# Will this change to a Trainium2 kernel pass its check?

The kernel runs 3 model parts in a row (fnetl, yuan, dsdec) on the 8 cores of one Trainium2 chip. It is written with Tile and Bass and kept as a source tree under src/, which a build step joins into one file. The check builds it, runs it in the instruction-level simulator with the race detector on, and compares the outputs with a reference. The source before the change passes.

## The change

~~~diff
--- a/src/dsdec/stage_cache.py
+++ b/src/dsdec/stage_cache.py
@@ -42,11 +42,11 @@
         m3, cos = a["M3"][:64, 0:64], a["TURN3"][:64, 0:1]
         dve.tick(nc.vector.scalar_tensor_tensor(m3, a["CB"][:64, IDENT : IDENT + 64], cos, a["M3"][:64, 64:128], ALU.mult, ALU.add))
         jobs = [(a["WUKT"][:, h, :], [a["WUK"][:, k, 128 * h : 128 * h + 128] for k in range(KC)], 128) for h in range(2)]
-        turn_tiles(kit, range(7), jobs + sequence_jobs(kit, 2), size=16.2)
+        turn_tiles(kit, range(7), jobs + sequence_jobs(kit, 0) + sequence_jobs(kit, 2), size=16.2)
         s.last()
-        s.ends(pe, *a.get("WUK", "LAT2", "ROT2", "CB"))
-        s.ends(act, *a.get("WUKT", "LATT2", "ROTT2"))
-        s.ends(dve, *a.get("WUKT", "LATT2", "ROTT2", "QP", "M3", "TURN3"))
+        s.ends(pe, *a.get("WUK", "LAT0", "ROT0", "LAT2", "ROT2", "CB"))
+        s.ends(act, *a.get("WUKT", "LATT0", "ROTT0", "LATT2", "ROTT2"))
+        s.ends(dve, *a.get("WUKT", "LATT0", "ROTT0", "LATT2", "ROTT2", "QP", "M3", "TURN3"))
         s.ends_all(pe, act, dve)
 def sequence_jobs(kit, b):
     a, jobs = kit.arena, []
--- a/src/fnetl/stage_norm.py
+++ b/src/fnetl/stage_norm.py
@@ -26,7 +26,7 @@
         pe.hold(nc.scalar, pe.tick(ins))
         act.tick(nc.scalar.copy(a["Y0R"][:ROWS, :], rows))
         kit.fill(s, 4, 13)
-        kit.stream.feed(until="ROT0", after=(pe, pe.n))
+        kit.stream.feed(until="UP1:0", after=(pe, pe.n))
         kit.fill(s, 4, 13)
         s.ends(act, a["Y0R"])
         s.last()
--- a/src/schedule.py
+++ b/src/schedule.py
@@ -21,8 +21,8 @@
 def run(tc, ins, outs):
     kit = Kit(tc, ins, outs)
     kit.stream.plan(
-        fnetl_loads.plan(kit), yuan_loads.plan(kit), dsdec_loads.sequence(kit, 1), dsdec_loads.sequence(kit, 0),
-        yuan_loads.gate_up(kit, 1), yuan_loads.down(kit), dsdec_loads.sequence(kit, 2), dsdec_loads.plan(kit),
+        fnetl_loads.plan(kit), yuan_loads.plan(kit), dsdec_loads.sequence(kit, 1), yuan_loads.gate_up(kit, 1),
+        yuan_loads.down(kit), dsdec_loads.sequence(kit, 0), dsdec_loads.sequence(kit, 2), dsdec_loads.plan(kit),
     )
     fnetl(kit)
     yuan(kit)
@@ -56,7 +56,6 @@
         stage_cache.turn(kit, 1, fill=10)
         yuan_norm.run(kit)
         exchange.start(*halves(kit, "H2T"), gather(a["LNR"][:, 80:120], a["RATE"][:]))
-        stage_cache.turn(kit, 0)
         exchange.arrive(block=True)
     yuan_ffn.first(kit)
     send(to_root(a["Y0R"][:80, :], a["Y0G"][:], lambda r: a["Y0G"][:, r, :]))
--- a/src/yuan/stage_ffn.py
+++ b/src/yuan/stage_ffn.py
@@ -9,22 +9,24 @@
     count, up_from = FT[m][1], 64 if FT[m][1] <= 64 else 0
     gate, up = (kit.arena.bank(bank, T) for bank in BANKS[m % 4])
     return gate[:count, :], up[up_from : up_from + count, :]
-def products(kit, m, half):
-    a, (first, count) = kit.arena, FT[m]
-    got = a[f"IN{half}"][:].rearrange("p r (k t) -> p r k t", k=KD // 2)
-    for k in range(KD // 2):
-        for out, name in zip(outputs(kit, m), ("GATE", "UP")):
-            ins = kit.nc.tensor.matmul(
-                out, a[f"{name}{half}"][:, k, first : first + count], got[:, :, k, :],
-                start=half == 0 and k == 0, stop=half == 1 and k == KD // 2 - 1,
-            )
+def products(kit, m, *quarters):
+    a, (first, count), per = kit.arena, FT[m], KD // 4
+    for quarter in quarters:
+        half, at = quarter // 2, per * (quarter % 2)
+        got = a[f"IN{half}"][:].rearrange("p r (k t) -> p r k t", k=KD // 2)
+        for k in range(at, at + per):
+            for out, name in zip(outputs(kit, m), ("GATE", "UP")):
+                ins = kit.nc.tensor.matmul(
+                    out, a[f"{name}{half}"][:, k, first : first + count], got[:, :, k, :],
+                    start=quarter == 0 and k == 0, stop=quarter == 3 and k == at + per - 1,
+                )
     return ins
 def first(kit):
     pe = kit.pe
     with kit.section("yuan_ffn_first") as s:
-        kit.stream.feed(until="UP1:1", after=(kit.pool, kit.pool.tick(kit.nc.gpsimd.nop())))
+        kit.pool.hold(kit.nc.sync, kit.pool.tick(kit.nc.gpsimd.nop()))
         for m in range(4):
-            ins = products(kit, m, 0)
+            ins = products(kit, m, 0, 1)
         pe.tick(ins)
         s.last()
         s.ends(pe, *kit.arena.get("IN0", "GATE0", "UP0"))
@@ -34,11 +36,14 @@
     with kit.section("yuan_ffn") as s:
         made = []
         kit.stream.feed(until="WO3")
+        for m in range(4):
+            products(kit, m, 2)
+        kit.stream.hold(nc.tensor, "GATE1:1", "UP1:1")
         for m, (_, count) in enumerate(FT):
             if m >= 4:
                 dve.hold(nc.tensor, made[m - 4])
-                products(kit, m, 0)
-            full = pe.tick(products(kit, m, 1))
+                products(kit, m, 0, 1, 2)
+            full = pe.tick(products(kit, m, 3))
             (gate, up), scaled, gated = outputs(kit, m), a["GT"][:count, m % 2], a["SG"][:count, m % 2, :]
             pe.hold(nc.vector, full)
             rate = a["RATE"][:count].rearrange("p r t -> p (r t)")
--- a/src/yuan/stage_norm.py
+++ b/src/yuan/stage_norm.py
@@ -9,7 +9,6 @@
         z, total = a["ZR"][:], a.bank(2, ROWS)
         for part in range(2):
             fold.start(kit, part, z)
-        kit.fill(s, 3, 35)
         full, scaled = [fold.receive(kit, s, part, part) for part in range(2)], []
         banks = [a.bank(part, 320).rearrange("p (m t) -> p m t", m=KZ) for part in range(2)]
         for part, bank in enumerate(banks):
@@ -28,6 +27,7 @@
             if part == 0:
                 kit.fill(s, 3, 4)
         pe.hold(nc.scalar, pe.tick(ins))
+        kit.fill(s, 3, 30)
         norm.inverse_rms(kit, total, ROWS, D)
         s.ends(act, a["LNR"])
         nc.scalar.preload_act_table(ACTF.Silu)
~~~

## Review

The diff reorders the load plan in src/schedule.py and drops the call of stage_cache.turn for sequence 0. Which calls in src/schedule.py surround those hunks, and in what order do the stages run?

~~~text
$ cat -n src/schedule.py | sed -n '1,80p'
1	from concourse import mybir
2	from src.common.exchange import gather, scatter, scatter_rows, scatter_tokens, to_root
3	from src.common.kit import Kit
4	from src.dsdec import config as dsdec_config
5	from src.dsdec import loads as dsdec_loads
6	from src.dsdec import stage_attend, stage_cache, stage_enter, stage_out, stage_queries
7	from src.dsdec import stage_ffn as dsdec_ffn
8	from src.dsdec import stage_finish as dsdec_finish
9	from src.fnetl import config as fnetl_config
10	from src.fnetl import loads as fnetl_loads
11	from src.fnetl import stage_ffn, stage_norm, stage_rows
12	from src.yuan import config as yuan_config
13	from src.yuan import loads as yuan_loads
14	from src.yuan import prepare, stage_attention, stage_finish
15	from src.yuan import stage_ffn as yuan_ffn
16	from src.yuan import stage_norm as yuan_norm
17	def spec():
18	    return {**fnetl_config.SPEC, **yuan_config.SPEC, **dsdec_config.SPEC}
19	def flat(t):
20	    return t[:].rearrange("p m t -> p (m t)")
21	def run(tc, ins, outs):
22	    kit = Kit(tc, ins, outs)
23	    kit.stream.plan(
24	        fnetl_loads.plan(kit), yuan_loads.plan(kit), dsdec_loads.sequence(kit, 1), dsdec_loads.sequence(kit, 0),
25	        yuan_loads.gate_up(kit, 1), yuan_loads.down(kit), dsdec_loads.sequence(kit, 2), dsdec_loads.plan(kit),
26	    )
27	    fnetl(kit)
28	    yuan(kit)
29	    dsdec(kit)
30	    assert not kit.stream.pending, kit.stream.pending[0].key
31	def halves(kit, name):
32	    return (gather(flat(kit.arena[f"{name}{part}"]), kit.arena[f"IN{part}"][:]) for part in range(2))
33	def scatter_parts(kit):
34	    return (scatter(kit.arena[f"OUT{part}"][:], kit.arena[f"SUM{part}"][:]) for part in range(2))
35	def rows_of(out):
36	    return out[:, :].rearrange("(r p) f -> p r f", r=8)
37	def store(kit, engine, *pairs):
38	    for _ in kit.exchange.on_root([engine.engine]):
39	        for out, rows in pairs:
40	            engine.dma_start(out, rows)
41	def fnetl(kit):
42	    a, exchange = kit.arena, kit.exchange
43	    stage_rows.run(kit, kit.nc.scalar.partition_id())
44	    exchange.send(*halves(kit, "X1B"))
45	    stage_ffn.run(kit)
46	    with exchange.over(*a.get("SUM0", "SUM1", "GZ", "RATEZ")):
47	        exchange.send(*scatter_parts(kit))
48	        prepare.turn_angles(kit, (4, 5))
49	        stage_norm.run(kit)
50	        exchange.send(gather(flat(a["ZR"]), a["GZ"][:]), gather(a["LNZ"][:, 40:80], a["RATEZ"][:]))
51	def yuan(kit):
52	    a, exchange, send = kit.arena, kit.exchange, kit.exchange.send
53	    with exchange.over(*a.get("SUM0", "SUM1", "IN0", "IN1", "RATE")):
54	        stage_attention.run(kit)
55	        send(*scatter_parts(kit))
56	        stage_cache.turn(kit, 1, fill=10)
57	        yuan_norm.run(kit)
58	        exchange.start(*halves(kit, "H2T"), gather(a["LNR"][:, 80:120], a["RATE"][:]))
59	        stage_cache.turn(kit, 0)
60	        exchange.arrive(block=True)
61	    yuan_ffn.first(kit)
62	    send(to_root(a["Y0R"][:80, :], a["Y0G"][:], lambda r: a["Y0G"][:, r, :]))
63	    store(kit, kit.nc.gpsimd, (rows_of(kit.outs[0]), a["Y0G"][:]))
64	    yuan_ffn.run(kit)
65	    last_rows = [gather(flat(a[f"P24{part}"]), a[f"GX{part}"][:]) for part in range(2)]
66	    rows = [scatter(a[f"OUT{part}"][:], a[f"IN{part}"][:]) for part in range(2)]
67	    send(*(x for pair in zip(last_rows, rows) for x in pair))
68	def dsdec(kit):
69	    nc, a, send = kit.nc, kit.arena, kit.exchange.send
70	    stage_cache.run(kit)
71	    stage_enter.run(kit)
72	    stage_queries.run(kit)
73	    send(scatter_tokens(a["QS"][:], a["GQ"][:]))
74	    stage_finish.run(kit, 0)
75	    kit.tc.no_sync_barrier()
76	    stage_attend.run(kit)
77	    send(*(scatter_rows(a["CTX"][32 * b : 32 * b + 16, :], a["GC"][8 * b : 8 * b + 8]) for b in range(3)))
78	    stage_finish.run(kit, 1)
79	    stage_out.run(kit)
80	    y1 = [a["Y1G"][64 * h : 64 * h + 40] for h in range(2)]
~~~

src/schedule.py lines 56-60 put turn(kit, 0) between exchange.start and arrive, and lines 64-70 run yuan_ffn.run before stage_cache.run. The diff moves sequence 0 into stage_cache.run. What tiles, sections and waits do turn, run and turn_tiles use in src/dsdec/stage_cache.py?

~~~text
$ cat -n src/dsdec/stage_cache.py | sed -n '1,75p'
1	from concourse import mybir
2	from src.common.constants import IDENT, TURN_D
3	from src.common.layout import cols
4	from src.dsdec.config import KC, TILES
5	ALU, BF = mybir.AluOpType, mybir.dt.bfloat16
6	FED_AFTER = 4
7	def turn_tiles(kit, banks, jobs, **fed):
8	    nc, a, pe = kit.nc, kit.arena, kit.pe
9	    left = []
10	    for n, (dst, tiles, rows) in enumerate(jobs):
11	        if n >= len(banks):
12	            line, count = left[n - len(banks)]
13	            line.hold(nc.tensor, count)
14	        width = 128 * len(tiles)
15	        out = a.bank(banks[n % len(banks)], width, rows=rows, dtype=BF)
16	        for j, tile in enumerate(tiles):
17	            ins = nc.tensor.transpose(out[:, 128 * j : 128 * j + 128], tile, a["CB"][:, :128])
18	        line, engine = (kit.dve, nc.vector) if n % 2 else (kit.act, nc.scalar)
19	        copy = nc.vector.tensor_copy if n % 2 else nc.scalar.copy
20	        pe.hold(engine, pe.tick(ins))
21	        if fed and n == FED_AFTER:
22	            kit.stream.feed(**fed, after=(pe, pe.n))
23	        left.append((line, line.tick(copy(dst, out))))
24	def turn(kit, b, fill=0, **fed):
25	    a, pe, act, dve = kit.arena, kit.pe, kit.act, kit.dve
26	    with kit.section(f"dsdec_turn{b}") as s:
27	        turn_tiles(kit, (4, 7, 5, 6), sequence_jobs(kit, b), **fed)
28	        if fill:
29	            kit.fill(s, 3, fill)
30	        s.last()
31	        s.ends(pe, *a.get(f"LAT{b}", f"ROT{b}", "CB"))
32	        s.ends(act, *a.get(f"LATT{b}", f"ROTT{b}"))
33	        s.ends(dve, *a.get(f"LATT{b}", f"ROTT{b}"))
34	        s.ends_all(pe, act, dve)
35	def run(kit):
36	    nc, a, pe, act, dve = kit.nc, kit.arena, kit.pe, kit.act, kit.dve
37	    with kit.section("dsdec_prepare") as s:
38	        nc.vector.memset(a["QP"][:], 0.0)
39	        turn = nc.vector.tensor_scalar_mul(a["M3"][:64, 64:128], a["CB"][:64, TURN_D : TURN_D + 64], a["TURN3"][:64, 1:2])
40	        dve.tick(turn)
41	        dve.chain()
42	        m3, cos = a["M3"][:64, 0:64], a["TURN3"][:64, 0:1]
43	        dve.tick(nc.vector.scalar_tensor_tensor(m3, a["CB"][:64, IDENT : IDENT + 64], cos, a["M3"][:64, 64:128], ALU.mult, ALU.add))
44	        jobs = [(a["WUKT"][:, h, :], [a["WUK"][:, k, 128 * h : 128 * h + 128] for k in range(KC)], 128) for h in range(2)]
45	        turn_tiles(kit, range(7), jobs + sequence_jobs(kit, 2), size=16.2)
46	        s.last()
47	        s.ends(pe, *a.get("WUK", "LAT2", "ROT2", "CB"))
48	        s.ends(act, *a.get("WUKT", "LATT2", "ROTT2"))
49	        s.ends(dve, *a.get("WUKT", "LATT2", "ROTT2", "QP", "M3", "TURN3"))
50	        s.ends_all(pe, act, dve)
51	def sequence_jobs(kit, b):
52	    a, jobs = kit.arena, []
53	    for k in range(KC):
54	        tiles = [a[f"LAT{b}"][:, t, cols(k)] for t in range(TILES)]
55	        jobs.append((a[f"LATT{b}"][:, k, :], tiles, 128))
56	    return jobs + [(a[f"ROTT{b}"][:64, :], [a[f"ROT{b}"][:, t, :] for t in range(TILES)], 64)]
~~~

src/dsdec/stage_cache.py lines 7-23 reuse a bank after the copy that emptied it, feed at job 4 (in run with size 16.2, line 45), and lines 46-50 end tiles; no printed line waits for a load of LAT0. Candidate hazards: an unwaited load, a feed that blocks, a tile ended wrongly. src/schedule.py imports Kit from src/common: how do plan, feed and hold of kit.stream work in src/common/stream.py?

~~~text
$ cat -n src/common/stream.py | sed -n '1,80p'
1	from collections import namedtuple
2	RING = 12
3	Load = namedtuple("Load", "key target dst src")
4	Ticket = namedtuple("Ticket", "section sem value")
5	def kilobytes(load):
6	    return load.dst.free_nbytes() / 1024
7	class Stream:
8	    def __init__(self, tc):
9	        self.nc = tc.nc
10	        self.sems = [tc.alloc_semaphore(f"stream_{i}") for i in range(RING)]
11	        self.counts = [0] * RING
12	        self.turn = 0
13	        self.section = None
14	        self.pending, self.tickets = [], {}
15	        self.side, self.side_count = tc.alloc_semaphore("stream_side"), 0
16	    def enter(self, section):
17	        self.section, self.counts, self.side_count = section, [0] * RING, 0
18	    def plan(self, *lists):
19	        for loads in lists:
20	            self.pending += loads
21	    def feed(self, size=None, *, until=None, after=None):
22	        if after:
23	            after[0].hold(self.nc.sync, after[1])
24	        if until:
25	            size = sum(map(kilobytes, self.pending[: 1 + max(i for i, x in enumerate(self.pending) if x.key == until)]))
26	        while self.pending and size >= kilobytes(self.pending[0]) - 0.01:
27	            load = self.pending.pop(0)
28	            size -= kilobytes(load)
29	            self.start(load)
30	    def aside(self, engine, loads):
31	        for load in loads:
32	            engine.dma_start(load.dst, load.src).then_inc(self.side, 16)
33	        self.side_count += 16 * len(loads)
34	        for load in loads:
35	            self.section.at(self.side, self.side_count, (load.target,))
36	            self.tickets[load.key] = [Ticket(self.section, self.side, self.side_count)]
37	    def start(self, load):
38	        engine = self.nc.sync
39	        i = self.turn % RING
40	        self.turn += 1
41	        if self.counts[i]:
42	            engine.wait_ge(self.sems[i], self.counts[i])
43	        engine.dma_start(load.dst, load.src).then_inc(self.sems[i], 16)
44	        self.counts[i] += 16
45	        self.section.at(self.sems[i], self.counts[i], (load.target,))
46	        self.tickets.setdefault(load.key, []).append(Ticket(self.section, self.sems[i], self.counts[i]))
47	    def hold(self, engine, *keys):
48	        for ticket in (t for key in keys for t in self.tickets[key]):
49	            if ticket.section is self.section:
50	                engine.wait_ge(ticket.sem, ticket.value)
~~~

src/common/stream.py lines 47-50 wait only for tickets of the current section, and line 45 ties each load of start to its target in that section. GATE1 and UP1 parts may thus be split between sections and their memory written sooner. Where are GATE1, UP1, LAT0, ROT0, LATT0 and the feeds named across src?

~~~text
$ grep -rnE 'GATE|UP[01{]|"UP"|LATT?[0{]|ROTT?[0{]|LAT|stream\.(feed|hold|enter|aside)|def (gate_up|sequence|down|plan)' src
src/common/section.py:10:        self.kit.stream.enter(self)
src/common/stream.py:18:    def plan(self, *lists):
src/common/constants.py:42:    kit.stream.aside(engine, loads + extra)
src/common/constants.py:44:    nc, dve, a, hold = kit.nc, kit.dve, kit.arena, kit.stream.hold
src/common/constants.py:53:    kit.stream.hold(nc.tensor, "VECR")
src/common/plan.py:70:    "GATE0": ("A", 0, (128, 8, 688), bf),
src/common/plan.py:71:    "UP0": ("A", 11008, (128, 8, 688), bf),
src/common/plan.py:72:    "GATE1": ("A", 22016, (128, 8, 688), bf),
src/common/plan.py:73:    "UP1": ("A", 33024, (128, 8, 688), bf),
src/common/plan.py:109:    "LATT0": ("B", 0, (128, 4, 1024), bf),
src/common/plan.py:110:    "LATT1": ("B", 8192, (128, 4, 1024), bf),
src/common/plan.py:111:    "LATT2": ("B", 16384, (128, 4, 1024), bf),
src/common/plan.py:112:    "ROTT0": ("B", 24576, (128, 1024), bf),
src/common/plan.py:117:    "LAT0": ("F", 0, (128, 8, 512), bf),
src/common/plan.py:118:    "LAT1": ("F", 8192, (128, 8, 512), bf),
src/common/plan.py:119:    "LAT2": ("F", 16384, (128, 8, 512), bf),
src/common/plan.py:120:    "ROT0": ("F", 24576, (128, 8, 64), bf),
src/fnetl/stage_rows.py:14:        kit.stream.feed(until="WU1:1")
src/fnetl/stage_ffn.py:47:def down(kit, s, filled, folds):
src/fnetl/stage_ffn.py:50:    kit.stream.hold(nc.tensor, "WD1:0", "WD1:1")
src/fnetl/stage_ffn.py:86:        kit.stream.feed(until="CSN", after=(pe, 3))
src/fnetl/dft.py:7:    nc, a, pe, act, dve, hold = kit.nc, kit.arena, kit.pe, kit.act, kit.dve, kit.stream.hold
src/fnetl/loads.py:4:def plan(kit):
src/fnetl/stage_norm.py:29:        kit.stream.feed(until="ROT0", after=(pe, pe.n))
src/dsdec/config.py:1:B, D, HEADS, LATENT, TURNED, PAST = 24, 2048, 16, 512, 64, 1024
src/dsdec/config.py:4:KC = LATENT // 128
src/dsdec/config.py:10:HEAD_ROW = LATENT + TURNED
src/dsdec/stage_cache.py:22:            kit.stream.feed(**fed, after=(pe, pe.n))
src/dsdec/stage_cache.py:31:        s.ends(pe, *a.get(f"LAT{b}", f"ROT{b}", "CB"))
src/dsdec/stage_cache.py:32:        s.ends(act, *a.get(f"LATT{b}", f"ROTT{b}"))
src/dsdec/stage_cache.py:33:        s.ends(dve, *a.get(f"LATT{b}", f"ROTT{b}"))
src/dsdec/stage_cache.py:47:        s.ends(pe, *a.get("WUK", "LAT2", "ROT2", "CB"))
src/dsdec/stage_cache.py:48:        s.ends(act, *a.get("WUKT", "LATT2", "ROTT2"))
src/dsdec/stage_cache.py:49:        s.ends(dve, *a.get("WUKT", "LATT2", "ROTT2", "QP", "M3", "TURN3"))
src/dsdec/stage_cache.py:51:def sequence_jobs(kit, b):
src/dsdec/stage_cache.py:54:        tiles = [a[f"LAT{b}"][:, t, cols(k)] for t in range(TILES)]
src/dsdec/stage_cache.py:55:        jobs.append((a[f"LATT{b}"][:, k, :], tiles, 128))
src/dsdec/stage_cache.py:56:    return jobs + [(a[f"ROTT{b}"][:64, :], [a[f"ROT{b}"][:, t, :] for t in range(TILES)], 64)]
src/dsdec/stage_attend.py:29:            q, keys = (a["QP"][:, k, b, :], a[f"LATT{b}"][:, k, cols]) if k < KC else (a["QP"][:64, k, b, :], a[f"ROTT{b}"][:64, cols])
src/dsdec/stage_attend.py:88:                p, lat = prt[:, t, 32 * b : 32 * b + 32], a[f"LAT{b}"][:, t, :]
(72 lines in all)
~~~

The printed lines place GATE1 at A 22016, UP1 at A 33024, LATT0 at B 0 and LAT0 at F 0 in src/common/plan.py; the list was cut at 40 of 72 lines, so the yuan feeds were not shown. Which other tiles lie on those offsets of A, B and F in src/common/plan.py?

~~~text
$ cat -n src/common/plan.py | sed -n '1,80p'
1	from concourse import mybir
2	bf, f32 = mybir.dt.bfloat16, mybir.dt.float32
3	REGIONS = {
4	    "K": 7552,
5	    "A": 44032,
6	    "B": 32768,
7	    "C": 24576,
8	    "D": 16384,
9	    "F": 27648,
10	    "H": 12288,
11	    "OUT": 10240,
12	    "IN": 10240,
13	    "W1": 2560,
14	    "W2": 6144,
15	    "W6": 4864,
16	    "W7": 1280,
17	    "W8": 1280,
18	    "W9": 1664,
19	    "W11": 4096,
20	    "W12": 768,
21	    "W13": 2304,
22	}
23	PLACES = {
24	    "CB": ("K", 0, (128, 640), bf),
25	    "ONES_B": ("K", 1280, (128, 128), bf),
26	    "IDF": ("K", 1536, (128, 128), f32),
27	    "VECB": ("K", 2048, (128, 108), bf),
28	    "YGA": ("K", 2272, (128, 16), f32),
29	    "EPS": ("K", 2336, (128, 1), f32),
30	    "TURN3": ("K", 2368, (128, 2), bf),
31	    "COS2": ("K", 2400, (128, 320), bf),
32	    "SIN2": ("K", 3040, (128, 320), bf),
33	    "M3": ("K", 3680, (128, 128), bf),
34	    "STAT": ("K", 4064, (128, 64), f32),
35	    "LNR": ("K", 4320, (128, 160), f32),
36	    "GCR": ("K", 4960, (3, 512), bf),
37	    "QP": ("K", 5984, (128, 5, 3, 32), bf),
38	    "MASK": ("K", 7488, (128, 1), f32),
39	    "ZERO": ("K", 6976, (128, 256), bf),
40	    "X": ("A", 0, (128, 5, 1024), bf),
41	    "CD": ("A", 10240, (128, 8, 1024), bf),
42	    "SD": ("A", 26624, (128, 8, 1024), bf),
43	    "CT": ("C", 0, (128, 2, 640), bf),
44	    "X1R": ("C", 0, (128, 8, 80), f32),
45	    "CTT": ("C", 2560, (128, 5, 160), bf),
46	    "PT": ("C", 4160, (128, 8, 2, 80), bf),
47	    "XO": ("C", 6720, (128, 1024), bf),
48	    "TABF": ("C", 8768, (128, 512), f32),
49	    "VECR": ("C", 10816, (128, 128), bf),
50	    "CSN": ("C", 11584, (80, 2, 4, 64), bf),
51	    "Y0R": ("W11", 2048, (128, 1024), bf),
52	    "H1": ("C", 15360, (128, 4, 640), bf),
53	    "WU1": ("D", 0, (128, 8, 512), bf),
54	    "WD1": ("D", 8192, (128, 4, 1024), bf),
55	    "FOLD": ("H", 0, (128, 4, 256), bf),
56	    "VS": ("W1", 0, (128, 8, 80), f32),
57	    "CV": ("W2", 0, (128, 8, 80), f32),
58	    "SQ": ("W2", 2560, (128, 8, 80), bf),
59	    "X1B0": ("W2", 3840, (128, 4, 80), bf),
60	    "X1B1": ("W2", 4480, (128, 4, 80), bf),
61	    "VB": ("W7", 0, (128, 8, 80), bf),
62	    "Y0T": ("W8", 0, (128, 8, 80), bf),
63	    "Y0G": ("D", 0, (80, 8, 1024), bf),
64	    "SUM0": ("H", 2048, (128, 8, 320), bf),
65	    "SUM1": ("H", 7168, (128, 8, 320), bf),
66	    "OUT0": ("OUT", 0, (128, 8, 320), bf),
67	    "OUT1": ("OUT", 5120, (128, 8, 320), bf),
68	    "IN0": ("IN", 0, (128, 8, 320), bf),
69	    "IN1": ("IN", 5120, (128, 8, 320), bf),
70	    "GATE0": ("A", 0, (128, 8, 688), bf),
71	    "UP0": ("A", 11008, (128, 8, 688), bf),
72	    "GATE1": ("A", 22016, (128, 8, 688), bf),
73	    "UP1": ("A", 33024, (128, 8, 688), bf),
74	    "WQ": ("B", 0, (128, 16, 256), bf),
75	    "WK": ("B", 8192, (128, 16, 256), bf),
76	    "WV": ("B", 16384, (128, 16, 256), bf),
77	    "WO": ("B", 24576, (128, 2, 2048), bf),
78	    "WDN": ("C", 0, (128, 6, 2048), bf),
79	    "ZR": ("W12", 0, (128, 8, 40), bf),
80	    "LNZ": ("K", 4960, (128, 80), f32),
~~~

The grep pointed at src/common/section.py line 10, where a section enters the stream. How does the section order loads and ends of tiles?

~~~text
$ cat -n src/common/section.py | sed -n '1,75p'
1	class Section:
2	    def __init__(self, kit, name):
3	        self.kit, self.done = kit, {}
4	        self.guard = kit.tc.tile_critical(name=name, done=self.done)
5	    def __enter__(self):
6	        for line in self.kit.lines:
7	            line.n = 0
8	        self.kit.arena.touched.clear()
9	        self.kit.arena.used.clear()
10	        self.kit.stream.enter(self)
11	        self.guard.__enter__()
12	        return self
13	    def ends(self, line, *tensors):
14	        self.at(line.sem, line.n, tensors)
15	    def ends_all(self, *lines):
16	        for line in lines:
17	            self.ends(line, *(self.kit.arena.banks[i] for i in sorted(self.kit.arena.touched)))
18	    def at(self, sem, value, tensors):
19	        self.done.setdefault((sem, value), []).extend(t[:] for t in tensors)
20	    def last(self):
21	        for line in self.kit.lines:
22	            if line.n:
23	                line.chain()
24	                line.tick(line.engine.nop())
25	                self.at(line.sem, line.n, ())
26	    def __exit__(self, *exc):
27	        listed = {t.name for tensors in self.done.values() for t in tensors}
28	        missing = {name for name in self.kit.arena.used if self.kit.arena.placed[name].name not in listed}
29	        assert exc[0] or not missing, f"done= leaves out {sorted(missing)}: the section would drain"
30	        for line in self.kit.lines:
31	            assert exc[0] or not line.n or (line.sem, line.n) in self.done, "last() is missing"
32	        return self.guard.__exit__(*exc)
~~~

Lines 72-73 and 40-42 put GATE1 and UP1 over SD and CD in A, and lines 74 and 43 put WQ and CT at B 0 and C 0, before LATT0; section.py lines 13-25 list tiles per semaphore value. Continuing from the cut at line 80: which later tiles in src/common/plan.py lie on B 0-8191, F 0-8191 and F 24576, and what does A hold later?

~~~text
$ cat -n src/common/plan.py | sed -n '81,160p'
81	    "RATEZ": ("W9", 0, (128, 8, 40), f32),
82	    "CRS": ("W1", 0, (128, 2, 320), f32),
83	    "GZ": ("C", 2560, (128, 8, 320), bf),
84	    "GZC": ("C", 7680, (128, 8, 320), bf),
85	    "PTT": ("D", 0, (128, 2, 3, 320), bf),
86	    "V": ("D", 3840, (128, 3, 256), bf),
87	    "P": ("D", 5376, (128, 2, 3, 320), bf),
88	    "QK": ("D", 9216, (128, 4, 320), bf),
89	    "AB": ("D", 11776, (128, 2, 2, 320), bf),
90	    "MIX": ("D", 14336, (128, 2, 320), bf),
91	    "X2": ("W1", 0, (128, 16, 40), f32),
92	    "GT": ("W2", 0, (128, 2, 2, 320), bf),
93	    "RATE": ("W7", 0, (128, 8, 40), f32),
94	    "SQ2": ("W2", 2560, (128, 16, 40), bf),
95	    "H2T0": ("W2", 3840, (128, 8, 40), bf),
96	    "H2T1": ("W2", 4480, (128, 8, 40), bf),
97	    "HID": ("W6", 0, (128, 6, 320), bf),
98	    "SG": ("W9", 0, (128, 2, 320), bf),
99	    "Y1T0": ("W8", 0, (128, 8, 40), bf),
100	    "Y1T1": ("W8", 640, (128, 8, 40), bf),
101	    "Y1G": ("B", 0, (104, 8, 1024), bf),
102	    "Y1R0": ("W11", 0, (128, 1024), bf),
103	    "Y1R1": ("OUT", 8192, (128, 1024), bf),
104	    "XM": ("W11", 0, (128, 16, 24), bf),
105	    "P240": ("W7", 0, (128, 8, 24), bf),
106	    "P241": ("W7", 384, (128, 8, 24), bf),
107	    "WG3": ("A", 0, (128, 16, 684), bf),
108	    "WU3": ("A", 21888, (128, 16, 684), bf),
109	    "LATT0": ("B", 0, (128, 4, 1024), bf),
110	    "LATT1": ("B", 8192, (128, 4, 1024), bf),
111	    "LATT2": ("B", 16384, (128, 4, 1024), bf),
112	    "ROTT0": ("B", 24576, (128, 1024), bf),
113	    "ROTT1": ("B", 26624, (128, 1024), bf),
114	    "ROTT2": ("B", 28672, (128, 1024), bf),
115	    "WQ3": ("D", 0, (128, 16, 384), bf),
116	    "WKV": ("D", 12288, (128, 16, 72), bf),
117	    "LAT0": ("F", 0, (128, 8, 512), bf),
118	    "LAT1": ("F", 8192, (128, 8, 512), bf),
119	    "LAT2": ("F", 16384, (128, 8, 512), bf),
120	    "ROT0": ("F", 24576, (128, 8, 64), bf),
121	    "ROT1": ("F", 25600, (128, 8, 64), bf),
122	    "ROT2": ("F", 26624, (128, 8, 64), bf),
123	    "WUK": ("H", 0, (128, 4, 256), bf),
124	    "WUV": ("H", 2048, (128, 4, 256), bf),
125	    "WUKT": ("B", 30720, (128, 2, 512), bf),
126	    "WO3": ("H", 4096, (128, 2, 2048), bf),
127	    "GX0": ("W2", 0, (128, 8, 192), bf),
128	    "GX1": ("W2", 3072, (128, 8, 192), bf),
129	    "X3T": ("W12", 0, (128, 16, 24), bf),
130	    "GO": ("OUT", 0, (128, 8, 384), bf),
131	    "X4": ("W1", 0, (128, 16, 24), f32),
132	    "DR": ("W2", 0, (128, 576), f32),
133	    "SQ3": ("W2", 2560, (128, 16, 24), bf),
134	    "H3T": ("W2", 3840, (128, 16, 24), bf),
135	    "PR": ("W6", 0, (128, 1040), bf),
136	    "PRT": ("W6", 2080, (128, 9, 96), bf),
137	    "CTX": ("W6", 3808, (128, 512), bf),
138	    "OS": ("W7", 0, (128, 16, 24), bf),
139	    "Y2T": ("W8", 0, (128, 16, 24), bf),
140	    "SG3": ("W9", 0, (128, 6, 24), bf),
141	    "GT3": ("W2", 0, (128, 2, 6, 24), f32),
142	    "FS0": ("W9", 576, (128, 8, 24), bf),
143	    "FS1": ("W9", 960, (128, 8, 24), bf),
144	    "HID3": ("W9", 1344, (128, 6, 24), bf),
145	    "Y2R0": ("W11", 0, (128, 1024), bf),
146	    "Y2R1": ("W11", 2048, (128, 1024), bf),
147	    "QS": ("OUT", 0, (24, 1224), bf),
148	    "GQ": ("OUT", 2464, (24, 1224), bf),
149	    "KT": ("W13", 0, (128, 3), bf),
150	    "GC": ("OUT", 6144, (24, 2, 512), bf),
151	    "GCT": ("W13", 1152, (128, 2, 4, 24), bf),
152	    "QB": ("W13", 1920, (128, 4, 24), bf),
153	    "MX3": ("W13", 2112, (128, 2, 24), bf),
154	    "LNT": ("W13", 2208, (128, 5, 3), bf),
155	    "PD": ("W13", 2240, (128, 3), bf),
156	    "LNB": ("W13", 64, (3, 512), bf),
157	}
~~~

In src/common/plan.py lines 40-157, F holds just LAT and ROT tiles, so nothing there overlaps LAT0; GATE1 and UP1 at A 22016-44031 cover the end of CD and all of SD. Which parts does gate_up in src/yuan/loads.py queue?

~~~text
$ grep -rnE 'gate_up|GATE|UP\{|Load\(|\[.(CD|SD).\]|"CD"|"SD"|stream\.(feed|hold)|kit\.fill|yield|return \[|s\.last|def (arrive|start|fill|bank|__getitem__|chain|hold|tick)|no_sync_barrier|drain|tile_critical' src/yuan/loads.py
6:    return [
7:        Load("CSN", csn, csn[:, c], kit.ins[name][:, :].rearrange("(i p) e -> p i e", i=4))
15:    return out + gate_up(kit, 0)
16:def gate_up(kit, half):
17:    gate, up = (layout.load(kit, f"{place}{half}", name, 2, 8 * half) for place, name in (("GATE", "yuan_w_gate"), ("UP", "yuan_w_up")))
21:    out = [Load("WDN", wd, wd[:, k, :], src[128 * k : 128 * k + 128, :]) for k in range(5)]
22:    return out + [Load("WDN", wd, wd[at : at + HID - 640, 5, :], src[640:HID, :]) for at in (0, 64)]
~~~

src/yuan/loads.py line 17 builds two parts per half for GATE and UP; the lines that join them and the users of CD and SD were not shown. Line 15 already queues GATE0 and UP0 in A. Who reads CD and SD anywhere in src, and how does the arena place overlapping tiles and record banks?

~~~text
$ grep -rnE '\bSD\b|\bCD\b|\{[a-z]+\}D|for pair in zip\(gate|placed|touched|used\b|tile_critical|def (fill|bank|chain|hold|tick|load)\b|stream\.feed|yuan_ffn"|kit\.fill' src
src/common/section.py:4:        self.guard = kit.tc.tile_critical(name=name, done=self.done)
src/common/section.py:8:        self.kit.arena.touched.clear()
src/common/section.py:9:        self.kit.arena.used.clear()
src/common/section.py:17:            self.ends(line, *(self.kit.arena.banks[i] for i in sorted(self.kit.arena.touched)))
src/common/section.py:28:        missing = {name for name in self.kit.arena.used if self.kit.arena.placed[name].name not in listed}
src/common/kit.py:20:    def fill(self, s, bank, count):
src/common/arena.py:7:        self.nc, self.placed = nc, {}
src/common/arena.py:15:        self.touched = set()
src/common/arena.py:16:        self.used = set()
src/common/arena.py:19:        self.used.add(name)
src/common/arena.py:20:        if name not in self.placed:
src/common/arena.py:26:            self.placed[name] = self.nc.alloc_sbuf_tensor_at(name, list(shape), dtype, offset=self.start[region] + offset)
src/common/arena.py:27:        return self.placed[name]
src/common/arena.py:30:    def bank(self, i, cols, *, rows=128, at=0, dtype=mybir.dt.float32):
src/common/arena.py:31:        self.touched.add(i)
src/common/lines.py:6:    def tick(self, instruction):
src/common/lines.py:10:    def hold(self, engine, count=None):
src/common/lines.py:12:    def chain(self):
src/common/stream.py:47:    def hold(self, engine, *keys):
src/common/plan.py:41:    "CD": ("A", 10240, (128, 8, 1024), bf),
src/common/plan.py:42:    "SD": ("A", 26624, (128, 8, 1024), bf),
src/common/layout.py:4:def load(kit, place, name, pieces=1, first=0):
src/build.py:158:def load(name):
src/fnetl/stage_rows.py:14:        kit.stream.feed(until="WU1:1")
src/fnetl/stage_rows.py:20:        count, rate = norm.centered(kit, full, banks, [a.bank(6, 80), a.bank(7, 80)], vec(kit, "fnetl_g_a0"), lambda n: kit.fill(s, 1, n))
src/fnetl/stage_rows.py:28:        s.ends(pe, *a.get("CB", "CT", "CTT", "X", "XO", "CD", "SD", "PT", "VECR", "VB", "SQ", "ONES_B"))
src/fnetl/stage_ffn.py:85:        kit.fill(s, BIAS_BANK - 1, 22)
src/fnetl/stage_ffn.py:86:        kit.stream.feed(until="CSN", after=(pe, 3))
src/fnetl/dft.py:56:        for c, place in enumerate(("CD", "SD")):
src/fnetl/loads.py:13:        for place, name in (("CD", "fnetl_cos_d"), ("SD", "fnetl_sin_d")):
src/fnetl/stage_norm.py:14:        fill = lambda n: kit.fill(s, 3, n)
src/fnetl/stage_norm.py:28:        kit.fill(s, 4, 13)
src/fnetl/stage_norm.py:29:        kit.stream.feed(until="ROT0", after=(pe, pe.n))
src/fnetl/stage_norm.py:30:        kit.fill(s, 4, 13)
src/dsdec/stage_cache.py:22:            kit.stream.feed(**fed, after=(pe, pe.n))
src/dsdec/stage_cache.py:29:            kit.fill(s, 3, fill)
src/dsdec/stage_ffn.py:12:        kit.fill(s, 4, 27)
src/dsdec/stage_finish.py:7:        kit.fill(s, 4, 18)
src/dsdec/stage_attend.py:96:        placed = place_queries(kit, (0, 1))
src/dsdec/stage_attend.py:99:        for line, count in placed:
(49 lines in all)
~~~

CD and SD are named only in stage_rows.py, dft.py and loads.py of src/fnetl and in src/common/plan.py, so their reader stage_rows precedes fnetl stage_norm; arena.py line 26 places tensors at fixed offsets. Open: does layout.load split GATE1 by k, and what order does gate_up queue?

~~~text
$ grep -rnE 'pieces|\bgate\b.*\bup\b|for pair in|def fill|range\(count\)|range\(n\)|warm|ZERO|wait_ge|then_inc|key=|f"\{place\}|block\b.*:' src
src/schedule.py:67:    send(*(x for pair in zip(last_rows, rows) for x in pair))
src/common/kit.py:20:    def fill(self, s, bank, count):
src/common/kit.py:21:        nc, zero = self.nc, self.arena["ZERO"]
src/common/kit.py:22:        for _ in range(count):
src/common/lines.py:7:        instruction.then_inc(self.sem, 1)
src/common/lines.py:11:        engine.wait_ge(self.sem, self.n if count is None else count)
src/common/lines.py:13:        self.engine.wait_ge(self.sem, self.n)
src/common/stream.py:32:            engine.dma_start(load.dst, load.src).then_inc(self.side, 16)
src/common/stream.py:42:            engine.wait_ge(self.sems[i], self.counts[i])
src/common/stream.py:43:        engine.dma_start(load.dst, load.src).then_inc(self.sems[i], 16)
src/common/stream.py:50:                engine.wait_ge(ticket.sem, ticket.value)
src/common/constants.py:49:    nc.vector.memset(a["ZERO"][:], 0.0)
src/common/plan.py:39:    "ZERO": ("K", 6976, (128, 256), bf),
src/common/layout.py:2:def cols(block):
src/common/layout.py:4:def load(kit, place, name, pieces=1, first=0):
src/common/layout.py:7:    whole, step = src[:, :].rearrange("(k p) f -> p k f", p=128), blocks // pieces
src/common/layout.py:8:    keys = [f"{place}:{i}" for i in range(pieces)] if pieces > 1 else [place]
src/common/layout.py:14:    return [one for pair in zip(first, second) for one in pair]
src/common/fold.py:8:    nc, a, got = kit.nc, kit.arena, kit.arena[f"{place}{part}"]
src/common/exchange.py:50:    def arrive(self, *, block=False):
src/fnetl/stage_rows.py:30:        s.ends(dve, *a.get("IDF", "CB", "VECB", "YGA", "ONES_B", "EPS", "ZERO", "CTT", "PT", "VB", "VS", "CV", "LNR"))
src/fnetl/dft.py:58:                hold(nc.tensor, f"{place}{k}")
src/fnetl/loads.py:15:            out.append(Load(f"{place}{k}", a[place], a[place][:, k : k + 2, :], rows[:, k : k + 2, :]))
src/dsdec/stage_ffn.py:39:            gate, up, gated = a["GT3"][:rows, 0, blocks, :], a["GT3"][:rows, 1, blocks, :], a["SG3"][:rows, blocks, :]
src/dsdec/new_token.py:15:    pieces = ((slice(0, FIRST), first), (slice(FIRST, LATENT), rest[:, : LATENT - FIRST]))
src/dsdec/new_token.py:16:    for j, (at, piece) in enumerate(pieces):
src/dsdec/new_token.py:23:    for at, piece in pieces:
src/yuan/project.py:13:        by_block = a["GZC"][:].rearrange("p k (r t) -> p k r t", r=8)
src/yuan/stage_ffn.py:10:    gate, up = (kit.arena.bank(bank, T) for bank in BANKS[m % 4])
src/yuan/stage_ffn.py:11:    return gate[:count, :], up[up_from : up_from + count, :]
src/yuan/stage_ffn.py:42:            (gate, up), scaled, gated = outputs(kit, m), a["GT"][:count, m % 2], a["SG"][:count, m % 2, :]
src/yuan/loads.py:17:    gate, up = (layout.load(kit, f"{place}{half}", name, 2, 8 * half) for place, name in (("GATE", "yuan_w_gate"), ("UP", "yuan_w_up")))
src/yuan/loads.py:18:    return layout.paired(gate, up)
src/yuan/attend.py:60:                block = a["P"][:rows, self.head, i, TT[j][0] : TT[j][0] + cols]
src/yuan/attend.py:61:                ins = nc.tensor.transpose(flat[:cols, at : at + rows], block, a["CB"][:rows, :rows])
~~~

layout.py lines 7-14 build pieces with step in k, and loads.py line 18 pairs them; kit.fill's body was shown in part. In yuan_ffn_first nc.sync now waits on the pool semaphore with no DMA behind it. Where does the Tile library define tile_critical and clear its semaphores?

~~~text
$ grep -rnE 'def tile_critical|class .*Critical|critical.*(done|clear|sem)|done=|(sem_clear|clear_sem|semaphore_clear|range_clear)|(clear|reset)s? .*(semaphore|counter)' lib/concourse
(library or docs, not printed)
~~~

The grep pointed to lib/concourse/tile_rust.pyi line 849 for the definition of tile_critical. How does a section with done= handle an engine such as nc.sync whose last instruction is a bare wait: is that wait ordered before the semaphore's clear or reuse?

~~~text
$ cat -n lib/concourse/tile_rust.pyi | sed -n '846,922p'
(library or docs, not printed)
~~~

The stub at tile_rust.pyi lines 849-855 gave the signature of tile_critical and nothing on clears, so the ordering of the bare nc.sync wait stays open. The placement and bank turns were read; the bodies of exchange and src/yuan/stage_norm.py were not. Does the changed kernel pass the check?

## Verdict

1. The change loads GATE1:0 and UP1:0 in fnetl's stage_norm, moves their second pieces into yuan_ffn, and turns sequence 0 in dsdec_prepare.
2. Memory: plan.py 72-73 puts GATE1 and UP1 over CD and SD (41-42). Src names those two in stage_rows, dft and loads of fnetl, and stage_rows runs first (schedule.py 43); section.py 13-19 lists the release. F holds just LAT and ROT tiles; LATT0 replaces WQ at B 0 and Y1G is taken later (schedule.py 80).
3. Partial tiles: layout.py 7-14 splits and pairs the pieces. Quarter 2 reads k 0-3 of half 1, quarter 3 reads k 4-7 behind stream.hold on both second pieces, whose tickets belong to yuan_ffn (stream.py 46-50). The first pieces rely on Tile's order between sections, likely sound, not read.
4. Banks: jobs grow from 2+5=7 to 2+5+5=12 on seven banks; stage_cache.py 11-13 waits for the copy that empties each reused bank. The ends lists name the new tiles.
5. Open: nc.sync's wait on the pool semaphore in yuan_ffn_first has no DMA behind it, so a clear could be unordered with it; the stub decided nothing. This weighs most, and Tile likely orders it.
6. Open with less weight: start beside arrive, and the moved fill in yuan_norm.

Forecast: passes.

## The check

~~~text
tile_stack_fnetl_yuan_dsdec.py: 41 modules, 1915 lines
Relative error of output 0 in the simulator: 2.731e-03
Relative error of output 1 in the simulator: 6.042e-03
Relative error of output 2 in the simulator: 7.212e-03
1 passed
~~~

## What the pass rests on

The kernel passed, so the open points did not fire; the output does not show why. The wait that point 3 of the verdict rests on is stream.hold for GATE1:1 and UP1:1. In src/yuan/stage_ffn.py, does anything else order the tensor engine's quarter 3 after those loads in yuan_ffn?

~~~text
$ cat -n src/yuan/stage_ffn.py | sed -n '1,75p'
1	from concourse import mybir
2	from src.common import evacuate, norm
3	from src.common.layout import cols
4	from src.yuan.config import FT, KD, LATE, ROWS, T
5	SILU, MULT = mybir.ActivationFunctionType.Silu, mybir.AluOpType.mult
6	BANKS = ((0, 1), (2, 3), (4, 5), (6, 7))
7	SHORT = FT[-1][1]
8	def outputs(kit, m):
9	    count, up_from = FT[m][1], 64 if FT[m][1] <= 64 else 0
10	    gate, up = (kit.arena.bank(bank, T) for bank in BANKS[m % 4])
11	    return gate[:count, :], up[up_from : up_from + count, :]
12	def products(kit, m, *quarters):
13	    a, (first, count), per = kit.arena, FT[m], KD // 4
14	    for quarter in quarters:
15	        half, at = quarter // 2, per * (quarter % 2)
16	        got = a[f"IN{half}"][:].rearrange("p r (k t) -> p r k t", k=KD // 2)
17	        for k in range(at, at + per):
18	            for out, name in zip(outputs(kit, m), ("GATE", "UP")):
19	                ins = kit.nc.tensor.matmul(
20	                    out, a[f"{name}{half}"][:, k, first : first + count], got[:, :, k, :],
21	                    start=quarter == 0 and k == 0, stop=quarter == 3 and k == at + per - 1,
22	                )
23	    return ins
24	def first(kit):
25	    pe = kit.pe
26	    with kit.section("yuan_ffn_first") as s:
27	        kit.pool.hold(kit.nc.sync, kit.pool.tick(kit.nc.gpsimd.nop()))
28	        for m in range(4):
29	            ins = products(kit, m, 0, 1)
30	        pe.tick(ins)
31	        s.last()
32	        s.ends(pe, *kit.arena.get("IN0", "GATE0", "UP0"))
33	        s.ends_all(pe)
34	def run(kit):
35	    nc, a, pe, act, dve = kit.nc, kit.arena, kit.pe, kit.act, kit.dve
36	    with kit.section("yuan_ffn") as s:
37	        made = []
38	        kit.stream.feed(until="WO3")
39	        for m in range(4):
40	            products(kit, m, 2)
41	        kit.stream.hold(nc.tensor, "GATE1:1", "UP1:1")
42	        for m, (_, count) in enumerate(FT):
43	            if m >= 4:
44	                dve.hold(nc.tensor, made[m - 4])
45	                products(kit, m, 0, 1, 2)
46	            full = pe.tick(products(kit, m, 3))
47	            (gate, up), scaled, gated = outputs(kit, m), a["GT"][:count, m % 2], a["SG"][:count, m % 2, :]
48	            pe.hold(nc.vector, full)
49	            rate = a["RATE"][:count].rearrange("p r t -> p (r t)")
50	            over = dve.tick(nc.vector.tensor_tensor(scaled[:, 0, :], gate, rate, MULT))
51	            dve.tick(nc.vector.tensor_tensor(scaled[:, 1, :], up, rate, MULT))
52	            dve.hold(nc.scalar, over)
53	            act.hold(nc.vector, act.tick(nc.scalar.activation(gated, scaled[:, 0, :], SILU)))
54	            dve.chain()
55	            if m == len(FT) - 1:
56	                nc.vector.tensor_tensor(a["HID"][64 : 64 + count, m, :], gated, scaled[:, 1, :], MULT)
57	            made.append(dve.tick(nc.vector.tensor_tensor(a["HID"][:count, m, :], gated, scaled[:, 1, :], MULT)))
58	        s.ends(act, a["GT"])
59	        s.ends(dve, *a.get("GT", "RATE"))
60	        s.ends(pe, *a.get("IN0", "IN1", "GATE0", "UP0", "GATE1", "UP1"))
61	        kit.stream.feed(10.8, after=(pe, full))
62	        nc.scalar.preload_act_table_set(norm.TABLES)
63	        def product(blocks, outs):
64	            for m, out in zip(blocks, outs):
65	                for k in range(len(FT) - 1):
66	                    if m == 0:
67	                        dve.hold(nc.tensor, made[k])
68	                    nc.tensor.matmul(out, a["WDN"][:, k, cols(m)], a["HID"][:, k, :], start=k == 0, stop=False)
69	            if blocks[0] == 0:
70	                dve.hold(nc.tensor, made[-1])
71	            return [
72	                nc.tensor.matmul(out, a["WDN"][half, len(FT) - 1, cols(m)], a["HID"][half, len(FT) - 1, :], start=False, stop=True)
73	                for half, m, out in zip((slice(0, SHORT), slice(64, 64 + SHORT)), blocks, outs)
74	            ]
75	        def last_rows(part):
~~~

In src/yuan/stage_ffn.py lines 38-46, line 41 is the one wait printed between the feed at line 38 and the first quarter 3 at line 46; the matmuls before it have no wait on those loads. Without line 41, does the check find a read of GATE1 or UP1 that nothing orders after its load?

Line 41 of src/yuan/stage_ffn.py makes the tensor engine wait for GATE1:1 and UP1:1, which line 38 starts in the same section, before quarter 3 reads k 4-7 of GATE1 and UP1 at line 46. Within that section no other printed wait ties those matmuls to the DMA. Without it the matmuls should overtake the loads: the detector should name a race on GATE1 or UP1, or the read check should find bytes last written through SD, which plan.py line 42 puts under them.

~~~diff
--- a/src/yuan/stage_ffn.py
+++ b/src/yuan/stage_ffn.py
@@ -38,7 +38,6 @@
         kit.stream.feed(until="WO3")
         for m in range(4):
             products(kit, m, 2)
-        kit.stream.hold(nc.tensor, "GATE1:1", "UP1:1")
         for m, (_, count) in enumerate(FT):
             if m >= 4:
                 dve.hold(nc.tensor, made[m - 4])
~~~

The check should fail in yuan_ffn: a RaceCondition between the load of GATE1 or UP1 and a tensor engine matmul, or likely first a read of GATE1 that finds bytes last written through SD.

~~~text
tile_stack_fnetl_yuan_dsdec.py: 41 modules, 1914 lines
E   concourse.bass_interp.WorkerRaceCondition: Worker process crashed during simulation: 1 (exit code 1), 2 (exit code 1), 3 (exit code 1), 4 (exit code 1), 5 (exit code 1), 6 (exit code 1), 7 (exit code 1), 8 (exit code 1)
E   Worker 1 raised bass_rust.RaceCondition: Single-core race (core 0)
E   READ(timed_kernel/GATE1_111) without proper synchronization with prior op WRITE(timed_kernel/GATE1_111) that updates stream_10 to 48, but this READ only waited on stream_10 >= 32. The prior op is SDMA packets on HWDGE queue of SP (qSPDynamicHW) engines 0,1,2,3,4,5,6,7,8,9,10,11,12,13,14,15 (#34 on engine 0).
E   Prior Instruction I-1939 :  SP DMACopy wait:S[stream_8]>=48 out=[dt.bfloat16@timed_kernel/GATE1_111_set+2752:[[5504, 128], [688, 4], [1, 688]]] in=[dt.bfloat16@yuan_w_gate_set+1056768:[[688, 128], [88064, 4], [1, 688]]] queue=qSPDynamicHW mode=Copy oob_is_err=True cce_op=AluOpType.bypass single_packet=False ant_dge_precooked=True  update:S[stream_10]+=16 layer=timed_kernel
E   Current Instruction I-2011 :  PE Matmult out=[dt.float32@bank0_set:[[512, 128], [1, 320]]] in=[dt.bfloat16@timed_kernel/IN1_495_set+160:[[2560, 128], [320, 8], [1, 40]], dt.bfloat16@timed_kernel/GATE1_111_set+2752:[[5504, 128], [1, 128]]] start_tensor_calc=False stop_tensor_calc=False tile_size=(128, 128) tile_position=(0, 0)  layer=timed_kernel
E   Prior WRITE AP: PhysicalAccessPattern(ap=[[5504, 128], [688, 4], [1, 688]], offset=2752, dtype=dt.bfloat16, dynamic_ap_info=None, memref='timed_kernel/GATE1_111', memsetref='timed_kernel/GATE1_111_set', shape_register=None, bass_ap=None)
E   Current READ AP: PhysicalAccessPattern(ap=[[5504, 128], [1, 128]], offset=2752, dtype=dt.bfloat16, dynamic_ap_info=None, memref='timed_kernel/GATE1_111', memsetref='timed_kernel/GATE1_111_set', shape_register=None, bass_ap=None)
E   Shadow view of prior WRITE:1116
E   Shadow view of current READ:1132
E   Prior Instruction Traceback:
E     File "test_sim_stack_fnetl_yuan_dsdec.py", line 1161, in test_tile_stack_fnetl_yuan_dsdec
E       _rtest()
E     File "test_sim_stack_fnetl_yuan_dsdec.py", line 867, in test_tile_stack_fnetl_yuan_dsdec
E       _ret = tile_stack_fnetl_yuan_dsdec_kernel(tc, ins, outs)
E     File "src/main.py:5, in tile_stack_fnetl_yuan_dsdec_kernel
E       schedule__run(tc, ins, outs)
E     File "src/schedule.py:28, in schedule__run
E       schedule__yuan(kit)
E     File "src/schedule.py:63, in schedule__yuan
E       yuan_stage_ffn__run(kit)
E     File "src/yuan/stage_ffn.py:38, in yuan_stage_ffn__run
E       kit.stream.feed(until="WO3")
E     File "src/common/stream.py:29, in feed
E       self.start(load)
E     File "src/common/stream.py:43, in start
E       engine.dma_start(load.dst, load.src).then_inc(self.sems[i], 16)
E   Current Instruction Traceback:
E     File "test_sim_stack_fnetl_yuan_dsdec.py", line 1161, in test_tile_stack_fnetl_yuan_dsdec
E       _rtest()
E     File "test_sim_stack_fnetl_yuan_dsdec.py", line 867, in test_tile_stack_fnetl_yuan_dsdec
E       _ret = tile_stack_fnetl_yuan_dsdec_kernel(tc, ins, outs)
E     File "src/main.py:5, in tile_stack_fnetl_yuan_dsdec_kernel
E       schedule__run(tc, ins, outs)
E     File "src/schedule.py:28, in schedule__run
E       schedule__yuan(kit)
E     File "src/schedule.py:63, in schedule__yuan
E       yuan_stage_ffn__run(kit)
E     File "src/yuan/stage_ffn.py:45, in yuan_stage_ffn__run
E       full = pe.tick(yuan_stage_ffn__products(kit, m, 3))
E     File "src/yuan/stage_ffn.py:19, in yuan_stage_ffn__products
E       ins = kit.nc.tensor.matmul(
E   caused by RuntimeError: in instruction I-2011: OpDebugInfo(OpDebugInfoData { op_name: None, tensorizer_id: None, filename: Some("tile_stack_fnetl_yuan_dsdec.py"), lineno: Some(1708), bass_funcname: Some("yuan_stage_ffn__products"), kernel_name: Some("test_tile_stack_fnetl_yuan_dsdec:timed_kernel"), 
E   (The other workers' errors are in this exception's `raised`, and on stderr.)
1 failed
~~~

## Why

In src/yuan/stage_ffn.py the changed yuan_ffn section starts the loads of GATE1:1 and UP1:1 at line 38, and quarter 3 reads those pieces at line 46. Between them, at line 41, stream.hold makes the tensor engine wait. With that line the kernel passed; with only that line removed, worker 1 raised RaceCondition: a matmul read GATE1 having waited for stream_10 >= 32, while the load raises it to 48. The message names GATE1, not UP1. The runs do not isolate the earlier loads in fnetl's stage_norm, the twelve jobs on seven banks or the bare nc.sync wait.

For GATE1:1, load and reader in one section held with the hold and raced without it, while the source before, starting that load in the earlier section yuan_ffn_first, passed without the hold.

Read before the verdict: src/schedule.py:1-80, src/dsdec/stage_cache.py:1-75, src/common/stream.py:1-80, src/common/plan.py:1-80, src/common/section.py:1-75, src/common/plan.py:81-160, lib/concourse/tile_rust.pyi:846-922.
